# Will this change to a Trainium2 kernel pass its check?

The kernel runs 3 model parts in a row (bertl, mixerl, mpt1b) on the 8 cores of one Trainium2 chip. It is written with Tile and Bass and kept as a source tree under src/, which a build step joins into one file. The check builds it, runs it in the instruction-level simulator with the race detector on, and compares the outputs with a reference. The source before the change passes.

## The change

~~~diff
--- a/src/bertl/attention.py
+++ b/src/bertl/attention.py
@@ -1,7 +1,8 @@
 from itertools import chain
-from src.bertl import inproj, probs, scores
+from src.bertl import inproj, probs, residual, scores
 from src.common.order import run, weave
 from src.common.section import Section
+FLIP_AT = 1
 def columns(k):
     nc, a, s = k.nc, k.a, k.s
     out = a.bank(7)[:, :22]
@@ -26,33 +27,43 @@
     other = scores.both(k, 0, ((0, 4), (4, 1)))
     weave(flips((6, 7, 8, 9), False), other)
     scores.rows(k) if k.rows_due else None
-    weave(inproj.queries_keys(k, 1, 0), other)
+    weave(chain(inproj.project(k, "wq", 1, 0, 128), inproj.project(k, "wk", 1, 0, 320)), other)
     run(other)
-    scores.rows(k)
-    run(inproj.queries_keys(k, 1, 320, dve=True))
+    run(inproj.project(k, "wk", 1, 320, 320, dve=True))
     while k.rows_due:
         scores.rows(k)
     k.max_banks = (6, 7, 2, 3)
-    other = scores.both(k, 1, ((0, 1), (1, 4)))
+    other = scores.both(k, 1, ((0, 1),))
     weave(inproj.values(k, 0), other)
     scores.rows(k)
-    weave(inproj.values(k, 1), other)
-    k.max_banks = (6, 7)
-    return other
-def attention(k):
+    run(inproj.values(k, 1))
+def group_a(k):
     a = k.a
     with Section(k, "attention") as s:
-        steps = probs.pipeline(k, project(k))
-        while next(steps) < 2:
-            pass
+        project(k)
+        residual.own(k)
+        k.turns = 1
+        run(probs.pipeline(k, (0, 1, 2), inproj.project(k, "wq", 1, 128, 512, dve=True)))
         s.ends(s.dve.last(), a["mixA"])
-        run(steps)
+        k.max_banks = (6, 7, 0, 1, 2, 3, 4, 5, 0, 1)
+        run(scores.maxima(k, 1, 1, 4))
         names = [f"x{j}" for j in range(10)] + [f"p{i}" for i in range(4)]
-        names += ["xT0", "xT1", "ident", "wq", "wk", "wv", "vecs0", "cols0", "q0", "q1", "k0", "k1", "v", "bv", "nm", "part", "neg", "ls", "rec"]
-        for line in (s.pe, s.act, s.dve):
+        names += ["xT0", "xT1", "ident", "ones", "wq", "wk", "wv", "vecs0", "cols0", "q0", "q1", "k0", "k1", "v", "bv", "nm", "part", "neg", "ls", "rec"]
+        leave(k, names)
+def leave(k, names):
+    a, s = k.a, k.s
+    for line in (s.pe, s.act, s.dve):
+        if line.last():
             s.ends(line.last(), *(a[n] for n in names))
-        for bank in range(0, 8, 2):
-            s.ends(k.free[bank], a.pairs[bank // 2])
-            s.ends(k.free[bank + 1], a.pairs[bank // 2])
-        s.ends(s.dve.last(), a["mixB"], a["ones"])
+    for bank in range(8):
+        for mark in k.free[bank] if isinstance(k.free[bank], list) else [k.free[bank]]:
+            if mark:
+                s.ends(mark, a.pairs[bank // 2])
+def group_b(k, flip):
+    with Section(k, "group_b") as s:
+        for i in probs.pipeline(k, (3,)):
+            if i == FLIP_AT:
+                flip(k)
+        s.ends(s.dve.last(), k.a["mixB"])
+        leave(k, ["ident", "q0", "q1", "k0", "k1", "v", "ls", "rec", *(f"p{i}" for i in range(4))])
 
--- a/src/bertl/inproj.py
+++ b/src/bertl/inproj.py
@@ -25,30 +25,31 @@
 def turn(k):
     k.turns += 1
     return 4 + k.turns % 2
+def project(k, w, b, c0, n, dve=False):
+    nc, a, s = k.nc, k.a, k.s
+    cols, i = slice(b * 640 + c0, b * 640 + c0 + n), turn(k)
+    bank = a.bank(i)[:, :n]
+    s.pe.wait(k.free[i], *(k.xt_ready[5 * b + j] for j in range(c0 // 128, (c0 + n + 127) // 128)))
+    for f in range(8):
+        mm = nc.tensor.matmul(bank, lhsT=a[w][:, f, :], rhs=a[f"xT{b}"][:, f, c0 : c0 + n], start=f == 0, stop=f == 7)
+        if f in (2, 5):
+            yield
+    full, k.free[i] = s.pe.mark(mm), []
+    for h in range(2):
+        hp = slice(64 * h, 64 * h + 64)
+        col = a["cols0"][hp, COL["b_" + w[1]] : COL["b_" + w[1]] + 1]
+        line = s.dve if h and dve else s.act
+        line.wait(full)
+        if h and dve:
+            inst = nc.vector.tensor_scalar(out=a[w[1] + "1"][hp, cols], in0=bank[hp], scalar1=col, scalar2=None, op0=ALU.add)
+        else:
+            inst = nc.scalar.activation(out=a[f"{w[1]}{h}"][hp, cols], in_=bank[hp], func=ACT.Identity, bias=col)
+        k.free[i].append(line.mark(inst))
+        k.qk_ready.setdefault((b, h), []).append(k.free[i][-1])
+    yield
 def queries_keys(k, b, c0, dve=False):
-    nc, a, s = k.nc, k.a, k.s
-    cols = slice(b * 640 + c0, b * 640 + c0 + 320)
-    for w, bias, out in (("wq", "b_q", "q"), ("wk", "b_k", "k")):
-        i = turn(k)
-        bank = a.bank(i)[:, :320]
-        s.pe.wait(k.free[i], *(m for j in range(5 if c0 else 3) for m in k.xt_ready[5 * b + j]))
-        for n in range(8):
-            mm = nc.tensor.matmul(bank, lhsT=a[w][:, n, :], rhs=a[f"xT{b}"][:, n, c0 : c0 + 320], start=n == 0, stop=n == 7)
-            if n in (2, 5):
-                yield
-        full = s.pe.mark(mm)
-        for h in range(2):
-            hp = slice(64 * h, 64 * h + 64)
-            col = a["cols0"][hp, COL[bias] : COL[bias] + 1]
-            line = s.dve if h and dve else s.act
-            line.wait(full)
-            if h and dve:
-                inst = nc.vector.tensor_scalar(out=a[out + "1"][hp, cols], in0=bank[hp], scalar1=col, scalar2=None, op0=ALU.add)
-            else:
-                inst = nc.scalar.activation(out=a[f"{out}{h}"][hp, cols], in_=bank[hp], func=ACT.Identity, bias=col)
-            k.qk_ready[b, h] = line.mark(inst)
-        k.free[i] = [k.qk_ready[b, 0], k.qk_ready[b, 1]]
-        yield
+    for w in ("wq", "wk"):
+        yield from project(k, w, b, c0, 320, dve)
 def values(k, b):
     nc, a, s = k.nc, k.a, k.s
     for t0, n in ((0, 4), (4, 1)):
--- a/src/bertl/outproj.py
+++ b/src/bertl/outproj.py
@@ -1,12 +1,14 @@
 from src.bertl.config import COL, EPS, GROUPS, ROWS
+from src.bertl.scores import rows
 from src.common import norms
 from src.common.ctx import ALU
 from src.common.flip import flip_rows
 from src.common.section import Section
-def _project(k, g):
+def _project(k, g, between=lambda: None):
     nc, a, s = k.nc, k.a, k.s
     rows, pair, marks = GROUPS[g][1], ROWS[g][3], []
     for n in range(2):
+        between() if n else None
         bank = a.pairs[pair][:rows, n, :]
         for r in range(8):
             mm = nc.tensor.matmul(bank, lhsT=a["recv" + g][:, r, :], rhs=a["wo"][:, r, n * 512 : (n + 1) * 512], start=r == 0, stop=r == 7)
@@ -31,26 +33,28 @@
         marks.append(norms.center(k, s.dve, a["nrm" + g][:, c], a[sn][:rows, c], mean, r, m))
     s.ends(marks[1], a["xb" + g], a[sn], a[f"ln{i}"])
     return marks
-def _flip(k, g, normed):
+def flip(k, g):
     a, s = k.a, k.s
     rows, pair = GROUPS[g][1], ROWS[g][3]
     x1T = a["x1T" + g]
     out = (lambda f: x1T[:, :, f, :]) if g == "A" else (lambda f: x1T[:, f, :])
-    for m in flip_rows(k, a["nrm" + g][:], rows, pair, [(slice(0, rows), out)], a["cols0"], COL["g_a"], COL["b_a"], *normed)[0]:
+    for m in flip_rows(k, a["nrm" + g][:], rows, pair, [(slice(0, rows), out)], a["cols0"], COL["g_a"], COL["b_a"])[0]:
         s.ends(m, x1T, a.pairs[pair], a["cols0"])
     s.ends(s.pe.last(), a["nrm" + g], a["ident"])
-def first(k):
-    with Section(k, "first"):
-        made = _project(k, "A")
-        normed = _norm(k, "A", made)
-        m = _project(k, "B")[1]
-        k.s.ends(m, k.a.pairs[ROWS["B"][3]])
-        _flip(k, "A", normed)
-def norm_b(k):
-    with Section(k, "norm_b"):
-        m = _norm(k, "B", [None, None])[1]
-        k.s.ends(m, k.a["nrmB"], k.a.pairs[ROWS["B"][3]])
+def project_a(k):
+    a = k.a
+    with Section(k, "project_a") as s:
+        made = _project(k, "A", lambda: rows(k, bank=2))
+        s.ends(k.free[2], a["q0"], a["q1"], a.pairs[1])
+        s.ends(s.pe.last(), a["nm"], a["ident"])
+        m = _norm(k, "A", made)[1]
+        s.ends(m, a["nrmA"], a.pairs[ROWS["A"][3]])
+def project_b(k):
+    a = k.a
+    with Section(k, "project_b") as s:
+        m = _norm(k, "B", _project(k, "B"))[1]
+        s.ends(m, a["nrmB"], a.pairs[ROWS["B"][3]])
 def flip_b(k):
     with Section(k, "flip_b"):
-        _flip(k, "B", [])
+        flip(k, "B")
 
--- a/src/bertl/plan.py
+++ b/src/bertl/plan.py
@@ -3,12 +3,12 @@
     "part": (4384, (128, 10, 2, 2), F32, 0, 1),
     "bv": (4544, (128, 128), BF, 0, 0),
     "neg": (4800, (128, 10, 2), F32, 0, 0),
-    "wo": (34816, (128, 8, 1024), BF, 0, 1),
+    "wo": (34816, (128, 8, 1024), BF, 0, 2),
     "hidB": (38912, (128, 4, 4, 128), BF, 3, 3),
     "wu": (51200, (128, 8, 512), BF, 0, 3),
     "wd": (59392, (128, 4, 1024), BF, 0, 3),
     "recvA": (86016, (128, 8, 96), BF, 0, 1),
-    "recvB": (87552, (128, 8, 64), BF, 0, 1),
+    "recvB": (87552, (128, 8, 64), BF, 0, 2),
     "y0B": (86016, (64, 1024), BF, 4, 5),
     "allxA0": (88576, (128, 8, 8, 48), BF, 0, 2),
     "allxA1": (94720, (128, 8, 8, 48), BF, 0, 2),
@@ -32,7 +32,7 @@
     "mixA": (176640, (128, 8, 96), BF, 0, 1),
     "mixB": (178176, (128, 8, 64), BF, 0, 1),
     "xbA": (183808, (96, 1024), F32, 0, 1),
-    "xbB": (187904, (64, 1024), F32, 0, 1),
+    "xbB": (187904, (64, 1024), F32, 0, 2),
     "xoA": (202240, (96, 1024), BF, 0, 1),
     "xoB": (204288, (64, 1024), BF, 0, 1),
     "nrmB": (192000, (64, 1024), BF, 1, 2),
--- a/src/bertl/probs.py
+++ b/src/bertl/probs.py
@@ -1,8 +1,7 @@
-from src.bertl.scores import rows
 from src.common.ctx import ACT, ALU
 from src.common.order import run
 LAG = 2
-CHUNKS = ((0, 0, 3, "A", 0, 1), (0, 3, 2, "A", 3, 1), (1, 0, 1, "A", 5, 0), (1, 1, 4, "B", 0, 0))
+CHUNKS = ((0, 0, 3, "A", 0, 1, 4), (0, 3, 2, "A", 3, 1, 6), (1, 0, 1, "A", 5, 0, 4), (1, 1, 4, "B", 0, 0, 4))
 def score(k, c, r):
     nc, a, s = k.nc, k.a, k.s
     b, t0, n = CHUNKS[c][:3]
@@ -20,8 +19,8 @@
     return e, slot
 def add(k, c, r, e, slot):
     nc, a, s = k.nc, k.a, k.s
-    b, _, n = CHUNKS[c][:3]
-    w, bank = n * 128, 4 + 2 * (c % 2)
+    b, _, n, _, _, _, bank = CHUNKS[c]
+    w = n * 128
     s.pe.wait(e, k.free[bank], k.free[bank + 1], k.v_ready[b])
     for h in range(2):
         lhsT = a["v"][:, 5 * b + r, 128 * h : 128 * h + 128]
@@ -29,18 +28,13 @@
     k.p_free[slot] = k.summed = s.pe.mark(mm)
 def divide(k, c):
     nc, a, s = k.nc, k.a, k.s
-    _, _, n, group, m0, _ = CHUNKS[c]
-    w, bank = n * 128, 4 + 2 * (c % 2)
+    _, _, n, group, m0, _, bank = CHUNKS[c]
+    w = n * 128
     b0, b1, ls, rec = a.bank(bank)[:, :w], a.bank(bank + 1)[:, :w], a["ls"][:, :w], a["rec"][:, :w]
-    if c == 1:
-        s.dve.wait(k.summed, k.rec_free)
-        nc.vector.reciprocal(out=rec[0:64], in_=b0[64:128])
-        e = s.dve.mark(nc.vector.reciprocal(out=rec[64:128], in_=b1[0:64]))
-    else:
-        s.act.wait(k.summed, k.rec_free)
-        nc.scalar.activation(out=ls[0:64], in_=b0[64:128], func=ACT.Ln)
-        s.act.wait(s.act.mark(nc.scalar.activation(out=ls[64:128], in_=b1[0:64], func=ACT.Ln)))
-        e = s.act.mark(nc.scalar.activation(out=rec, in_=ls, func=ACT.Exp, scale=-1.0))
+    s.act.wait(k.summed, k.rec_free)
+    nc.scalar.activation(out=ls[0:64], in_=b0[64:128], func=ACT.Ln)
+    s.act.wait(s.act.mark(nc.scalar.activation(out=ls[64:128], in_=b1[0:64], func=ACT.Ln)))
+    e = s.act.mark(nc.scalar.activation(out=rec, in_=ls, func=ACT.Exp, scale=-1.0))
     view = "p (j s q) -> p j s q"
     out = a["mix" + group][:].rearrange("p s (j q) -> p j s q", q=16)[:, m0 : m0 + n]
     s.dve.wait(e)
@@ -48,23 +42,19 @@
         hp = slice(64 * h, 64 * h + 64)
         i0, i1 = (x[hp].rearrange(view, s=8, q=16) for x in (src, rec))
         k.free[bank + h] = k.rec_free = s.dve.mark(nc.vector.tensor_tensor(out=out[hp], in0=i0, in1=i1, op=ALU.mult))
-def pipeline(k, maxima):
-    steps = [(c, r) for c in range(len(CHUNKS)) for r in range(5)]
-    made, due, done = [], {}, -1
+def pipeline(k, chunks, other=iter(())):
+    steps = [(c, r) for c in chunks for r in range(5)]
+    made, due = [], {}
     for i in range(len(steps) + LAG):
         if i < len(steps):
             made.append(score(k, *steps[i]))
-        if i < 3:
-            run(maxima, 2 if i < 2 else None)
+        run(other, 1)
         if i >= LAG:
             c, r = steps[i - LAG]
             add(k, c, r, *made[i - LAG])
             if r == 4:
-                due[i + CHUNKS[c][5]] = c
-        if i == 3:
-            rows(k, bank=6)
+                due[min(i + CHUNKS[c][5], len(steps) + LAG - 1)] = c
         if i in due:
-            done = due[i]
-            divide(k, done)
-        yield done
+            divide(k, due[i])
+        yield i
 
--- a/src/bertl/residual.py
+++ b/src/bertl/residual.py
@@ -2,13 +2,13 @@
 from src.common import norms
 from src.common.ctx import ALU
 from src.common.section import Section
-def residual(k):
-    a, v = k.a, k.nc.vector
-    with Section(k, "residual") as s:
-        for n in "AB":
-            m = s.dve.mark(v.tensor_tensor(out=a["xb" + n][:], in0=a["xo" + n][:], in1=a["r_bo"][: GROUPS[n][1]], op=ALU.add))
-        m = s.dve.mark(v.tensor_tensor(out=a["r_bab"][:], in0=a["r_ba"][:], in1=a["r_bd"][:], op=ALU.add))
-        s.ends(m, *(a[n] for n in ("xbA", "xbB", "xoA", "xoB", "r_bo", "r_bab", "r_ba", "r_bd")))
+def own(k):
+    a, s, v = k.a, k.s, k.nc.vector
+    for n in "AB":
+        m = s.dve.mark(v.tensor_tensor(out=a["xb" + n][:], in0=a["xo" + n][:], in1=a["r_bo"][: GROUPS[n][1]], op=ALU.add))
+        s.ends(m, a["xb" + n], a["xo" + n], a["r_bo"])
+    m = s.dve.mark(v.tensor_tensor(out=a["r_bab"][:], in0=a["r_ba"][:], in1=a["r_bd"][:], op=ALU.add))
+    s.ends(m, a["r_bab"], a["r_ba"], a["r_bd"])
 def keep(k, g):
     a = k.a
     rows = GROUPS[g][1]
--- a/src/bertl/scores.py
+++ b/src/bertl/scores.py
@@ -2,11 +2,13 @@
 from src.common.ctx import ALU, AX
 def maxima(k, b, i0, n):
     nc, a, s = k.nc, k.a, k.s
+    k.max_at = 0
     tiles = slice(5 * b + i0, 5 * b + i0 + n)
     keys = b * 640
     for i in range(n + 1):
         for h in range(2):
-            c = k.max_banks[(2 * i + h) % len(k.max_banks)]
+            c = k.max_banks[k.max_at % len(k.max_banks)]
+            k.max_at += 1
             bank = a.bank(c)
             s.pe.wait(k.free[c], k.qk_ready[b, h])
             for t in range(n) if i == n else (i,):
@@ -30,15 +32,14 @@
 def rows(k, bank=None):
     nc, a, s = k.nc, k.a, k.s
     b, i0, n, neg = k.rows_due.pop(0)
-    i = bank or turn(k)
+    i = turn(k) if bank is None else bank
     s.pe.wait(k.free[i], neg)
     for t in range(n):
         mm = nc.tensor.matmul(a.bank(i)[:, t * 128 : (t + 1) * 128], lhsT=a["nm"][:, 5 * b + i0 + t, :], rhs=a["ident"][:], start=True, stop=True)
-    line, copy = (s.dve, nc.vector.tensor_copy) if bank else (s.act, nc.scalar.copy)
-    line.wait(s.pe.mark(mm))
+    s.act.wait(s.pe.mark(mm))
     cols = slice((5 * b + i0) * 128, (5 * b + i0 + n) * 128)
-    copy(out=a["q0"][64:66, cols], in_=a.bank(i)[64:66, : n * 128])
-    k.free[i] = line.mark(copy(out=a["q1"][0:2, cols], in_=a.bank(i)[0:2, : n * 128]))
+    nc.scalar.copy(out=a["q0"][64:66, cols], in_=a.bank(i)[64:66, : n * 128])
+    k.free[i] = s.act.mark(nc.scalar.copy(out=a["q1"][0:2, cols], in_=a.bank(i)[0:2, : n * 128]))
     for t in range(5 * b + i0, 5 * b + i0 + n):
         k.row_ready[t] = k.free[i]
 def both(k, b, parts):
--- a/src/schedule.py
+++ b/src/schedule.py
@@ -3,7 +3,7 @@
 from src.bertl import loads as bertl_loads
 from src.bertl import outproj, residual, secondnorm
 from src.bertl import plan as bertl_plan
-from src.bertl.attention import attention
+from src.bertl.attention import group_a, group_b
 from src.common import consts, mlp, plan, stream
 from src.common.arena import Arena, plan_of
 from src.common.ctx import BF, Ctx
@@ -52,34 +52,33 @@
 def first_link(k):
     a = k.a
     with Link(k, "attention", 4, [a[n][:] for n in ("recvA", "recvB", "allxA0", "allxA1")]) as link:
-        attention(k)
+        group_a(k)
         link.scatter(a["recvA"][:], a["mixA"][:], "R p S t -> S p R t")
+        outproj.project_a(k)
+        group_b(k, lambda k: outproj.flip(k, "A"))
+        for c in range(2):
+            link.gather(a[f"allxA{c}"][:], a["x1TA"][:, c], "R p k t -> S p R k t", hold=c == 0)
         k.nc.scalar.preload_act_table_set("gelu_apprx_tanh_and_others")
         link.scatter(a["recvB"][:], a["mixB"][:], "R p S t -> S p R t")
-        residual.residual(k)
-        warm(k, 8, 0)
-        outproj.first(k)
-        consts.columns(k, "vecs1", "cols1", 0)
-        warm(k, 24, 0)
-        for c in range(2):
-            link.gather(a[f"allxA{c}"][:], a["x1TA"][:, c], "R p k t -> S p R k t", hold=c == 0)
 def second_link(k):
     a = k.a
     outs = [a[n][:] for n in ("allxB", *(f"rp{j}" for j in range(6)), "ht", "ot")]
     with Link(k, "tokens", 10, [*outs, k.every[0][0:768, :]]) as link:
-        outproj.norm_b(k)
+        residual.keep(k, "A")
+        consts.columns(k, "vecs1", "cols1", 0)
         mpt1b_loads.up(k)
         for m in range(4):
             up(k, "wu", "allxA0", "hidA0", m, "bertl")
-        outproj.flip_b(k)
-        link.gather(a["allxB"][:], a["x1TB"][:], "R p k t -> S p R k t")
-        residual.keep(k, "A")
         for j in range(6):
             down(k, "wd", f"hidA{j // 3}", j % 3, f"part{j}")
             send_part(k, link, f"rp{j}", f"part{j}")
+            if j == 0:
+                outproj.project_b(k)
             for m in range(2 * j, 2 * j + 2) if j < 2 else ():
                 up(k, "wu", "allxA1", "hidA1", m, "bertl")
             if j == 2:
+                outproj.flip_b(k)
+                link.gather(a["allxB"][:], a["x1TB"][:], "R p k t -> S p R k t")
                 residual.keep(k, "B")
         up(k, "wu", "allxB", "hidB", 0, "bertl")
         for tiles in ([0, 1, 2, 3], [4], [5]):
~~~

## Review

No result is printed yet; the change reorders attention, the output projection and the first two links. What order of sections, links and exchanges does schedule.py fix before and after the changed part?

~~~text
$ cat -n src/schedule.py | sed -n '1,80p'
1	from itertools import islice
2	from src.bertl import config as bertl
3	from src.bertl import loads as bertl_loads
4	from src.bertl import outproj, residual, secondnorm
5	from src.bertl import plan as bertl_plan
6	from src.bertl.attention import attention
7	from src.common import consts, mlp, plan, stream
8	from src.common.arena import Arena, plan_of
9	from src.common.ctx import BF, Ctx
10	from src.common.exchange import Link
11	from src.common.output import copy_out, rows_out, send_piece, store_pieces
12	from src.common.section import Sems
13	from src.common.warm import warm
14	from src.mixerl import channelnorm, finish, tokenmix, tokennorm
15	from src.mixerl import config as mixerl
16	from src.mixerl import loads as mixerl_loads
17	from src.mixerl import plan as mixerl_plan
18	from src.mpt1b import config as mpt1b
19	from src.mpt1b import finish as mpt1b_finish
20	from src.mpt1b import fold, norm
21	from src.mpt1b import loads as mpt1b_loads
22	from src.mpt1b import plan as mpt1b_plan
23	def run(tc, ins, outs):
24	    k = Ctx(tc, ins, outs)
25	    k.a = Arena(tc.nc, plan_of([plan.PLAN, bertl_plan.PLAN, mixerl_plan.PLAN, mpt1b_plan.PLAN]))
26	    k.sems, k.stream = Sems(tc), stream.Stream(k)
27	    k.every = [tc.nc.dram_tensor(f"every{i}", list(o.shape), BF) for i, o in enumerate(outs)]
28	    with tc.manual_schedule():
29	        tc.nc.scalar.preload_act_table_set("natural_log_exp_and_others")
30	        bertl_loads.head(k)
31	        consts.matrices(k)
32	        bertl_loads.value_bias(k)
33	        bertl_loads.own_rows(k)
34	        k.stream.use(stream.BODY)
35	        bertl_loads.rest(k)
36	        bertl_loads.vectors(k, "vecs1", mixerl.VECS)
37	        mixerl_loads.weights(k)
38	        k.pid = tc.nc.sync.partition_id()
39	        first_link(k)
40	        second_link(k)
41	        third_link(k)
42	        fourth_link(k)
43	def up(k, w, x, hid, m, layer):
44	    k.stream.drip()
45	    cols, col = ("cols0", bertl.COL["b_up"]) if layer == "bertl" else ("cols1", mixerl.COL["b_c0up"])
46	    mlp.up(k, k.a[w], k.a[x], k.a[hid], m, k.a[cols], col)
47	def down(k, w, hid, j, part):
48	    k.stream.drip()
49	    mlp.down(k, k.a[w], k.a[hid], j, k.a[part])
50	def send_part(k, link, dst, src):
51	    link.scatter(k.a[dst][:], k.a[src][:], "R (S q) n -> S (R q) n", S=8)
52	def first_link(k):
53	    a = k.a
54	    with Link(k, "attention", 4, [a[n][:] for n in ("recvA", "recvB", "allxA0", "allxA1")]) as link:
55	        attention(k)
56	        link.scatter(a["recvA"][:], a["mixA"][:], "R p S t -> S p R t")
57	        k.nc.scalar.preload_act_table_set("gelu_apprx_tanh_and_others")
58	        link.scatter(a["recvB"][:], a["mixB"][:], "R p S t -> S p R t")
59	        residual.residual(k)
60	        warm(k, 8, 0)
61	        outproj.first(k)
62	        consts.columns(k, "vecs1", "cols1", 0)
63	        warm(k, 24, 0)
64	        for c in range(2):
65	            link.gather(a[f"allxA{c}"][:], a["x1TA"][:, c], "R p k t -> S p R k t", hold=c == 0)
66	def second_link(k):
67	    a = k.a
68	    outs = [a[n][:] for n in ("allxB", *(f"rp{j}" for j in range(6)), "ht", "ot")]
69	    with Link(k, "tokens", 10, [*outs, k.every[0][0:768, :]]) as link:
70	        outproj.norm_b(k)
71	        mpt1b_loads.up(k)
72	        for m in range(4):
73	            up(k, "wu", "allxA0", "hidA0", m, "bertl")
74	        outproj.flip_b(k)
75	        link.gather(a["allxB"][:], a["x1TB"][:], "R p k t -> S p R k t")
76	        residual.keep(k, "A")
77	        for j in range(6):
78	            down(k, "wd", f"hidA{j // 3}", j % 3, f"part{j}")
79	            send_part(k, link, f"rp{j}", f"part{j}")
80	            for m in range(2 * j, 2 * j + 2) if j < 2 else ():
~~~

The diff imports Section from src/common/section.py. How does a Section turn ends and marks into waits, and what does line.last() return when an engine has issued nothing?

~~~text
$ cat -n src/common/section.py | sed -n '1,47p'
1	class Line:
2	    def __init__(self, section, eng, sem):
3	        self.section, self.eng, self.sem, self.n, self.seen = section, eng, sem, 0, {}
4	    def mark(self, inst):
5	        inst.then_inc(self.sem, 1)
6	        self.n += 1
7	        return self, self.n
8	    def wait(self, *marks):
9	        for m in marks:
10	            if isinstance(m, list):
11	                self.wait(*m)
12	            elif m is not None and m[0].section is self.section and self.seen.get(m[0], 0) < m[1]:
13	                self.eng.wait_ge(m[0].sem, m[1])
14	                self.seen[m[0]] = m[1]
15	    def last(self):
16	        return (self, self.n) if self.n else None
17	class Sems:
18	    def __init__(self, tc):
19	        names = ("pe", "act", "dve", "pool")
20	        self.sets = [{n: tc.alloc_semaphore(f"{n}_{i}") for n in names} for i in range(3)]
21	        self.turn = 0
22	    def take(self):
23	        self.turn += 1
24	        return self.sets[self.turn % len(self.sets)]
25	class Section:
26	    def __init__(self, k, name):
27	        self.k, self.name = k, name
28	    def __enter__(self):
29	        nc, sems = self.k.nc, self.k.sems.take()
30	        self.pe = Line(self, nc.tensor, sems["pe"])
31	        self.act = Line(self, nc.scalar, sems["act"])
32	        self.dve = Line(self, nc.vector, sems["dve"])
33	        self.pool = Line(self, nc.gpsimd, sems["pool"])
34	        self.done = {}
35	        self.k.s = self
36	        self.guard = self.k.tc.tile_critical(name=self.name, done=self.done)
37	        self.guard.__enter__()
38	        return self
39	    def ends(self, mark, *tensors):
40	        if mark[0].section is self:
41	            self.done.setdefault((mark[0].sem, mark[1]), []).extend(t[:] for t in tensors)
42	    def __exit__(self, *exc):
43	        if exc[0] is None:
44	            for line in (self.pe, self.act, self.dve, self.pool):
45	                if line.n:
46	                    self.done.setdefault((line.sem, line.n), [])
47	        return self.guard.__exit__(*exc)
~~~

Which byte ranges and lifetimes does bertl/plan.py give to wo, recvB, xbB, nrmB, mixB and the attention tiles?

~~~text
$ cat -n src/bertl/plan.py | sed -n '1,59p'
1	from src.common.ctx import BF, F32
2	PLAN = {
3	    "part": (4384, (128, 10, 2, 2), F32, 0, 1),
4	    "bv": (4544, (128, 128), BF, 0, 0),
5	    "neg": (4800, (128, 10, 2), F32, 0, 0),
6	    "wo": (34816, (128, 8, 1024), BF, 0, 1),
7	    "hidB": (38912, (128, 4, 4, 128), BF, 3, 3),
8	    "wu": (51200, (128, 8, 512), BF, 0, 3),
9	    "wd": (59392, (128, 4, 1024), BF, 0, 3),
10	    "recvA": (86016, (128, 8, 96), BF, 0, 1),
11	    "recvB": (87552, (128, 8, 64), BF, 0, 1),
12	    "y0B": (86016, (64, 1024), BF, 4, 5),
13	    "allxA0": (88576, (128, 8, 8, 48), BF, 0, 2),
14	    "allxA1": (94720, (128, 8, 8, 48), BF, 0, 2),
15	    "allxB": (100864, (128, 8, 8, 64), BF, 1, 3),
16	    "xT0": (129536, (128, 8, 640), BF, 0, 0),
17	    "xT1": (139776, (128, 8, 640), BF, 0, 0),
18	    "s": (133632, (128, 1024), F32, 1, 3),
19	    "t": (137728, (128, 1024), F32, 1, 3),
20	    "s2": (141824, (128, 1024), F32, 1, 4),
21	    "x1TA": (145920, (128, 2, 8, 48), BF, 1, 1),
22	    "t2": (145920, (128, 1024), F32, 2, 4),
23	    "wq": (150016, (128, 8, 128), BF, 0, 0),
24	    "wk": (152064, (128, 8, 128), BF, 0, 0),
25	    "wv": (154112, (128, 8, 128), BF, 0, 0),
26	    "q0": (156160, (128, 1280), BF, 0, 1),
27	    "q1": (158720, (128, 1280), BF, 0, 1),
28	    "k0": (161280, (128, 1280), BF, 0, 1),
29	    "k1": (163840, (128, 1280), BF, 0, 1),
30	    "v": (168960, (128, 10, 256), BF, 0, 1),
31	    "nm": (174080, (128, 10, 128), BF, 0, 1),
32	    "mixA": (176640, (128, 8, 96), BF, 0, 1),
33	    "mixB": (178176, (128, 8, 64), BF, 0, 1),
34	    "xbA": (183808, (96, 1024), F32, 0, 1),
35	    "xbB": (187904, (64, 1024), F32, 0, 1),
36	    "xoA": (202240, (96, 1024), BF, 0, 1),
37	    "xoB": (204288, (64, 1024), BF, 0, 1),
38	    "nrmB": (192000, (64, 1024), BF, 1, 2),
39	    "nrmA": (196096, (96, 1024), BF, 1, 1),
40	    "r_bab": (198144, (96, 1024), F32, 0, 2),
41	    "x1TB": (202240, (128, 8, 64), BF, 2, 2),
42	    "hidA0": (203264, (128, 4, 3, 128), BF, 2, 2),
43	    "hidA1": (206336, (128, 4, 3, 128), BF, 2, 2),
44	    "y0A": (209408, (96, 1024), BF, 2, 4),
45	}
46	for _i, _n in enumerate(("bo", "ga", "ba", "gm", "bm", "bd")):
47	    PLAN["r_" + _n] = (67584 + 2048 * _i, (96, 1024), BF, 0, 4 if _n in ("gm", "bm") else 2)
48	for _i in range(4):
49	    PLAN[f"p{_i}"] = (109056 + 2048 * _i, (128, 2, 512), BF, 1, 1)
50	PLAN["ls"] = (117248, (128, 512), F32, 1, 1)
51	PLAN["rec"] = (119296, (128, 512), F32, 1, 1)
52	for _j in range(10):
53	    PLAN[f"x{_j}"] = (109056 + 2048 * _j, (128, 1024), BF, 0, 0)
54	for _j in range(6):
55	    PLAN[f"part{_j}"] = (109056 + 2048 * _j, (128, 1024), BF, 2, 3)
56	    PLAN[f"rp{_j}"] = (121344 + 2048 * _j, (128, 1024), BF, 1, 3)
57	for _j in range(4):
58	    PLAN[f"part{6 + _j}"] = (43008 + 2048 * _j, (128, 1024), BF, 3, 4)
59	    PLAN[f"rp{6 + _j}"] = (100864 + 2048 * _j, (128, 1024), BF, 4, 4)
~~~

How does the arena use the two lifetime numbers of a plan entry, and how are PSUM banks and pairs placed?

~~~text
$ cat -n src/common/arena.py | sed -n '1,37p'
1	from src.common.ctx import BF, F32
2	BASE = 16512
3	SIZE = 212800
4	BYTES = {BF: 2, F32: 4}
5	def plan_of(layers):
6	    plan = {}
7	    for rows in layers:
8	        for name, row in rows.items():
9	            assert name not in plan, name
10	            plan[name] = row
11	    return plan
12	def check(plan):
13	    spans = []
14	    for name, (off, shape, dt, first, last) in plan.items():
15	        size = BYTES[dt]
16	        for n in shape[1:]:
17	            size *= n
18	        assert off % 32 == 0 and off + size <= SIZE, (name, off, size)
19	        spans.append((off, off + size, first, last, name))
20	    spans.sort()
21	    for i, (lo, hi, first, last, name) in enumerate(spans):
22	        for lo2, hi2, first2, last2, name2 in spans[i + 1 :]:
23	            if lo2 >= hi:
24	                break
25	            assert last < first2 or last2 < first, f"{name} [{lo}, {hi}) and {name2} [{lo2}, {hi2}) share bytes in one phase"
26	class Arena:
27	    def __init__(self, nc, plan):
28	        check(plan)
29	        self.nc, self.plan, self.placed = nc, plan, {}
30	        self.pairs = [nc.alloc_psum_tensor(f"pair{i}", [128, 2, 512], F32) for i in range(4)]
31	    def __getitem__(self, name):
32	        if name not in self.placed:
33	            off, shape, dt, _, _ = self.plan[name]
34	            self.placed[name] = self.nc.alloc_sbuf_tensor_at(name, list(shape), dt, offset=BASE + off)
35	        return self.placed[name]
36	    def bank(self, i):
37	        return self.pairs[i // 2][:, i % 2, :]
~~~

section.py showed that Line.wait skips marks of another section, so cross-section order rests on Section.ends. Which accesses do maxima, rows and both make in scores.py?

~~~text
$ cat -n src/bertl/scores.py | sed -n '1,46p'
1	from src.bertl.inproj import turn
2	from src.common.ctx import ALU, AX
3	def maxima(k, b, i0, n):
4	    nc, a, s = k.nc, k.a, k.s
5	    tiles = slice(5 * b + i0, 5 * b + i0 + n)
6	    keys = b * 640
7	    for i in range(n + 1):
8	        for h in range(2):
9	            c = k.max_banks[(2 * i + h) % len(k.max_banks)]
10	            bank = a.bank(c)
11	            s.pe.wait(k.free[c], k.qk_ready[b, h])
12	            for t in range(n) if i == n else (i,):
13	                lhsT = a[f"q{h}"][:, (5 * b + i0 + t) * 128 : (5 * b + i0 + t + 1) * 128]
14	                kh = a[f"k{h}"]
15	                out, rhs = (bank, kh[:, keys : keys + 512]) if i < n else (bank[:, t * 128 : (t + 1) * 128], kh[:, keys + 512 : keys + 640])
16	                mm = nc.tensor.matmul(out, lhsT=lhsT, rhs=rhs, start=True, stop=True)
17	            s.dve.wait(s.pe.mark(mm))
18	            if i < n:
19	                out, src = a["part"][:, 5 * b + i0 + i, 1 - h, 0:1], bank
20	            else:
21	                out, src = a["part"][:, tiles, 1 - h, 1], bank[:, : n * 128].rearrange("p (t r) -> p t r", t=n)
22	            k.free[c] = last = s.dve.mark(nc.vector.tensor_reduce(out=out, in_=src, axis=AX.X, op=ALU.max))
23	            yield
24	    s.dve.wait(last)
25	    neg, cols = a["neg"][:, tiles], a["nm"][:, tiles, :].rearrange("p t (h z) -> p t h z", h=2)
26	    high, low = cols[:, :, :, 0], cols[:, :, :, 1]
27	    s.dve.wait(s.dve.mark(nc.vector.tensor_reduce(out=neg, in_=a["part"][:, tiles], axis=AX.X, op=ALU.max, negate=True)))
28	    s.dve.wait(s.dve.mark(nc.vector.tensor_copy(out=high, in_=neg)))
29	    k.rows_due.append((b, i0, n, s.dve.mark(nc.vector.tensor_tensor(out=low, in0=neg, in1=high, op=ALU.subtract))))
30	def rows(k, bank=None):
31	    nc, a, s = k.nc, k.a, k.s
32	    b, i0, n, neg = k.rows_due.pop(0)
33	    i = bank or turn(k)
34	    s.pe.wait(k.free[i], neg)
35	    for t in range(n):
36	        mm = nc.tensor.matmul(a.bank(i)[:, t * 128 : (t + 1) * 128], lhsT=a["nm"][:, 5 * b + i0 + t, :], rhs=a["ident"][:], start=True, stop=True)
37	    line, copy = (s.dve, nc.vector.tensor_copy) if bank else (s.act, nc.scalar.copy)
38	    line.wait(s.pe.mark(mm))
39	    cols = slice((5 * b + i0) * 128, (5 * b + i0 + n) * 128)
40	    copy(out=a["q0"][64:66, cols], in_=a.bank(i)[64:66, : n * 128])
41	    k.free[i] = line.mark(copy(out=a["q1"][0:2, cols], in_=a.bank(i)[0:2, : n * 128]))
42	    for t in range(5 * b + i0, 5 * b + i0 + n):
43	        k.row_ready[t] = k.free[i]
44	def both(k, b, parts):
45	    for i0, n in parts:
46	        yield from maxima(k, b, i0, n)
~~~

plan.py gave first and last phases for p0 to p3, ls and rec as 1. In probs.py before the change, which engines touch p, ls, rec, v and the banks, and which waits guard them?

~~~text
$ cat -n src/bertl/probs.py | sed -n '1,69p'
1	from src.bertl.scores import rows
2	from src.common.ctx import ACT, ALU
3	from src.common.order import run
4	LAG = 2
5	CHUNKS = ((0, 0, 3, "A", 0, 1), (0, 3, 2, "A", 3, 1), (1, 0, 1, "A", 5, 0), (1, 1, 4, "B", 0, 0))
6	def score(k, c, r):
7	    nc, a, s = k.nc, k.a, k.s
8	    b, t0, n = CHUNKS[c][:3]
9	    w = n * 128
10	    cols = slice((5 * b + t0) * 128, (5 * b + t0 + n) * 128)
11	    keys = slice((5 * b + r) * 128, (5 * b + r + 1) * 128)
12	    i = k.pair_turn = (k.pair_turn + 1) % 2
13	    slot = k.p_turn = (k.p_turn + 1) % 4
14	    s.pe.wait(k.free[2 * i], k.free[2 * i + 1], *(k.row_ready[5 * b + t] for t in range(t0, t0 + n)))
15	    for h in range(2):
16	        mm = nc.tensor.matmul(a.pairs[i][:, h, :w], lhsT=a[f"k{h}"][:, keys], rhs=a[f"q{h}"][:, cols], start=True, stop=True)
17	    s.act.wait(s.pe.mark(mm), k.p_free[slot])
18	    e = s.act.mark(nc.scalar.activation(out=a[f"p{slot}"][:, :, :w], in_=a.pairs[i][:, :, :w], func=ACT.Exp, scale=0.125))
19	    k.free[2 * i] = k.free[2 * i + 1] = e
20	    return e, slot
21	def add(k, c, r, e, slot):
22	    nc, a, s = k.nc, k.a, k.s
23	    b, _, n = CHUNKS[c][:3]
24	    w, bank = n * 128, 4 + 2 * (c % 2)
25	    s.pe.wait(e, k.free[bank], k.free[bank + 1], k.v_ready[b])
26	    for h in range(2):
27	        lhsT = a["v"][:, 5 * b + r, 128 * h : 128 * h + 128]
28	        mm = nc.tensor.matmul(a.bank(bank + h)[:, :w], lhsT=lhsT, rhs=a[f"p{slot}"][:, h, :w], start=r == 0, stop=r == 4)
29	    k.p_free[slot] = k.summed = s.pe.mark(mm)
30	def divide(k, c):
31	    nc, a, s = k.nc, k.a, k.s
32	    _, _, n, group, m0, _ = CHUNKS[c]
33	    w, bank = n * 128, 4 + 2 * (c % 2)
34	    b0, b1, ls, rec = a.bank(bank)[:, :w], a.bank(bank + 1)[:, :w], a["ls"][:, :w], a["rec"][:, :w]
35	    if c == 1:
36	        s.dve.wait(k.summed, k.rec_free)
37	        nc.vector.reciprocal(out=rec[0:64], in_=b0[64:128])
38	        e = s.dve.mark(nc.vector.reciprocal(out=rec[64:128], in_=b1[0:64]))
39	    else:
40	        s.act.wait(k.summed, k.rec_free)
41	        nc.scalar.activation(out=ls[0:64], in_=b0[64:128], func=ACT.Ln)
42	        s.act.wait(s.act.mark(nc.scalar.activation(out=ls[64:128], in_=b1[0:64], func=ACT.Ln)))
43	        e = s.act.mark(nc.scalar.activation(out=rec, in_=ls, func=ACT.Exp, scale=-1.0))
44	    view = "p (j s q) -> p j s q"
45	    out = a["mix" + group][:].rearrange("p s (j q) -> p j s q", q=16)[:, m0 : m0 + n]
46	    s.dve.wait(e)
47	    for h, src in enumerate((b0, b1)):
48	        hp = slice(64 * h, 64 * h + 64)
49	        i0, i1 = (x[hp].rearrange(view, s=8, q=16) for x in (src, rec))
50	        k.free[bank + h] = k.rec_free = s.dve.mark(nc.vector.tensor_tensor(out=out[hp], in0=i0, in1=i1, op=ALU.mult))
51	def pipeline(k, maxima):
52	    steps = [(c, r) for c in range(len(CHUNKS)) for r in range(5)]
53	    made, due, done = [], {}, -1
54	    for i in range(len(steps) + LAG):
55	        if i < len(steps):
56	            made.append(score(k, *steps[i]))
57	        if i < 3:
58	            run(maxima, 2 if i < 2 else None)
59	        if i >= LAG:
60	            c, r = steps[i - LAG]
61	            add(k, c, r, *made[i - LAG])
62	            if r == 4:
63	                due[i + CHUNKS[c][5]] = c
64	        if i == 3:
65	            rows(k, bank=6)
66	        if i in due:
67	            done = due[i]
68	            divide(k, done)
69	        yield done
~~~

arena.py showed four PSUM pairs of two banks. In inproj.py before the change, which marks are set in xt_ready, qk_ready and free, and with what shapes?

~~~text
$ cat -n src/bertl/inproj.py | sed -n '1,71p'
1	from src.bertl.config import COL
2	from src.common.ctx import ACT, ALU
3	def flip_tile(k, j, dve=True):
4	    nc, a, s = k.nc, k.a, k.s
5	    x, out = a[f"x{j}"], a[f"xT{j // 5}"]
6	    c = slice(j % 5 * 128, (j % 5 + 1) * 128)
7	    k.xt_ready[j] = []
8	    for half in range(2):
9	        i = 2 * (j % 2) + half
10	        bank = a.bank(i)
11	        s.pe.wait(k.free[i])
12	        for n in range(4):
13	            f = 4 * half + n
14	            mm = nc.tensor.matmul(bank[:, n * 128 : (n + 1) * 128], lhsT=x[:, f::8], rhs=a["ident"][:], start=True, stop=True)
15	        full = s.pe.mark(mm)
16	        src, dst = bank.rearrange("p (n t) -> p n t", n=4), out[:, 4 * half : 4 * half + 4, c]
17	        if half and dve:
18	            s.dve.wait(full)
19	            k.free[i] = s.dve.mark(nc.vector.tensor_copy(out=dst, in_=src))
20	        else:
21	            s.act.wait(full)
22	            k.free[i] = s.act.mark(nc.scalar.copy(out=dst, in_=src))
23	        k.xt_ready[j].append(k.free[i])
24	        yield
25	def turn(k):
26	    k.turns += 1
27	    return 4 + k.turns % 2
28	def queries_keys(k, b, c0, dve=False):
29	    nc, a, s = k.nc, k.a, k.s
30	    cols = slice(b * 640 + c0, b * 640 + c0 + 320)
31	    for w, bias, out in (("wq", "b_q", "q"), ("wk", "b_k", "k")):
32	        i = turn(k)
33	        bank = a.bank(i)[:, :320]
34	        s.pe.wait(k.free[i], *(m for j in range(5 if c0 else 3) for m in k.xt_ready[5 * b + j]))
35	        for n in range(8):
36	            mm = nc.tensor.matmul(bank, lhsT=a[w][:, n, :], rhs=a[f"xT{b}"][:, n, c0 : c0 + 320], start=n == 0, stop=n == 7)
37	            if n in (2, 5):
38	                yield
39	        full = s.pe.mark(mm)
40	        for h in range(2):
41	            hp = slice(64 * h, 64 * h + 64)
42	            col = a["cols0"][hp, COL[bias] : COL[bias] + 1]
43	            line = s.dve if h and dve else s.act
44	            line.wait(full)
45	            if h and dve:
46	                inst = nc.vector.tensor_scalar(out=a[out + "1"][hp, cols], in0=bank[hp], scalar1=col, scalar2=None, op0=ALU.add)
47	            else:
48	                inst = nc.scalar.activation(out=a[f"{out}{h}"][hp, cols], in_=bank[hp], func=ACT.Identity, bias=col)
49	            k.qk_ready[b, h] = line.mark(inst)
50	        k.free[i] = [k.qk_ready[b, 0], k.qk_ready[b, 1]]
51	        yield
52	def values(k, b):
53	    nc, a, s = k.nc, k.a, k.s
54	    for t0, n in ((0, 4), (4, 1)):
55	        i = turn(k)
56	        bank = a.bank(i)
57	        s.pe.wait(k.free[i], *(m for j in range(5) for m in k.xt_ready[5 * b + j]))
58	        for t in range(n):
59	            for f in range(8):
60	                lhsT = a[f"xT{b}"][:, f, (t0 + t) * 128 : (t0 + t + 1) * 128]
61	                out = bank[:, t * 128 : (t + 1) * 128]
62	                nc.tensor.matmul(out, lhsT=lhsT, rhs=a["wv"][:, f, :], start=f == 0, stop=False)
63	            mm = nc.tensor.matmul(out, lhsT=a["ones"][:], rhs=a["bv"][:], start=False, stop=True)
64	            if t < n - 1:
65	                yield
66	        s.act.wait(s.pe.mark(mm))
67	        src = bank[:, : n * 128].rearrange("p (t h e) -> p t h e", t=n, h=2)
68	        dst = a["v"][:, 5 * b + t0 : 5 * b + t0 + n, :].rearrange("p t (x e) -> p t x e", x=4)[:, :, 0:4:3, :]
69	        k.free[i] = s.act.mark(nc.scalar.copy(out=dst, in_=src))
70	        k.v_ready[b] = k.free[i]
71	        yield
~~~

The plan stretches wo, recvB and xbB to phase 2, and schedule.py line 25 joins the mpt1b plan to it: which of its entries lie on those bytes, and which phases do they hold?

~~~text
$ grep -rnE . src/mpt1b/plan.py
1:from src.common.ctx import BF, F32
2:PLAN = {
3:    "odd": (6144, (16, 2, 1024), BF, 4, 5),
4:    "palln": (127488, (128, 8, 8, 32), BF, 4, 5),
5:    "fold0": (137728, (128, 512), F32, 4, 4),
6:    "fold1": (139776, (128, 512), F32, 4, 4),
7:    "phid": (96768, (128, 8, 2, 128), BF, 5, 5),
8:    "pn": (117248, (96, 1024), BF, 5, 5),
9:    "pnT": (119296, (128, 8, 32), BF, 5, 5),
10:}
11:for _i, _at in enumerate((187904, 196096, 51200, 59392)):
12:    PLAN[f"pwd{_i}"] = (_at, (128, 8, 512), BF, 4, 5)
13:for _i in range(2):
14:    PLAN[f"pwu{_i}"] = (150016 + 16384 * _i, (128, 16, 512), BF, 2, 5)
15:for _i in range(8):
16:    PLAN[f"prp{_i}"] = (100864 + 1024 * _i, (128, 512), BF, 5, 5)
17:    PLAN[f"ppart{_i}"] = (109056 + 1024 * _i, (128, 512), BF, 5, 5)
18:    PLAN[f"y2_{_i}"] = (67584 + 1024 * _i, (16, 512), BF, 5, 5)
~~~

schedule.py line 25 also joins the mixerl plan. Does an entry of that file share bytes with wo from 34816, recvB from 87552 or xbB from 187904 in phase 2?

~~~text
$ cat -n src/mixerl/plan.py | sed -n '1,27p'
1	from src.common.ctx import BF, F32
2	PLAN = {
3	    "wtu": (6144, (128, 6, 512), BF, 0, 3),
4	    "wtd": (12288, (128, 4, 768), BF, 0, 3),
5	    "cwu": (18432, (128, 8, 512), BF, 0, 4),
6	    "cwd": (26624, (128, 4, 1024), BF, 0, 4),
7	    "r_gt": (79872, (96, 1024), BF, 0, 4),
8	    "r_bt": (81920, (96, 1024), BF, 0, 4),
9	    "r_bcd": (83968, (96, 1024), BF, 0, 4),
10	    "ht": (4544, (128, 6, 128), BF, 1, 3),
11	    "ot": (194048, (96, 1024), BF, 1, 3),
12	    "x1m": (183808, (96, 1024), F32, 3, 4),
13	    "h": (187904, (96, 1024), BF, 3, 3),
14	    "h1": (189952, (128, 4, 128), BF, 3, 3),
15	    "o2": (190976, (128, 6, 128), BF, 3, 3),
16	    "n1": (196096, (96, 1024), BF, 3, 3),
17	    "n1T0": (206848, (128, 8, 64), BF, 3, 4),
18	    "n1T1": (207872, (128, 8, 32), BF, 3, 4),
19	    "alln0": (88576, (128, 8, 8, 64), BF, 3, 4),
20	    "alln1": (96768, (128, 8, 8, 32), BF, 3, 4),
21	    "mhid0": (109056, (128, 4, 4, 128), BF, 4, 4),
22	    "mhid1": (113152, (128, 4, 2, 128), BF, 4, 4),
23	    "y1": (204800, (96, 1024), BF, 4, 5),
24	}
25	for _j, _at in enumerate((67584, 69632, 71680, 77824, 133632, 135680)):
26	    PLAN[f"mpart{_j}"] = (115200 + 2048 * _j, (128, 1024), BF, 4, 4)
27	    PLAN[f"mrp{_j}"] = (_at, (128, 1024), BF, 4, 4)
~~~

No plan entry printed shares phase-2 bytes with wo, recvB or xbB. schedule.py showed Link taking a count of 4 and gather a hold flag. Before and after the change the order of scatters and gathers differs: what do Link, scatter, gather and hold do in exchange.py?

~~~text
$ grep -rnE . src/common/exchange.py
1:from src.common import layout
2:class Link:
3:    def __init__(self, k, name, sends, outs):
4:        self.k, self.name, self.n = k, name, 0
5:        self.guard = k.tc.collective(replica_groups=layout.GROUPS, shared_outs=outs, sems=sends)
6:    def __enter__(self):
7:        self.cc = self.guard.__enter__()
8:        self.k.link = self
9:        return self
10:    def __exit__(self, *exc):
11:        assert exc[0] or self.n == len(self.cc.sems), (self.name, self.n)
12:        return self.guard.__exit__(*exc)
13:    def take(self):
14:        self.n += 1
15:        return self.cc.sems[self.n - 1]
16:    def _send(self, out, in_, hold, **word):
17:        sem = self.take()
18:        inc = self.cc.remote_dma_broadcast_einops(out, in_, remote_sem=sem, **word)
19:        self.cc.wait_inc(sem, inc, acquire=[out], block_collective=hold)
20:    def scatter(self, out, in_, pattern, hold=False, **sizes):
21:        self._send(out, in_, hold, rearrange=pattern, sizes=sizes or None)
22:    def gather(self, out, in_, pattern, hold=False, **sizes):
23:        self._send(out, in_, hold, repeat=pattern, sizes=sizes or None)
~~~

exchange.py passes hold as block_collective to wait_inc. outproj.py indexes ROWS[g][3] as the PSUM pair of a group. Which pair do groups A and B use in config.py, and which statistics tile?

~~~text
$ cat -n src/bertl/config.py | sed -n '1,8p'
1	TILES = 10
2	BLOCK = 5
3	GROUPS = {"A": (range(6), 96), "B": (range(6, 10), 64)}
4	EPS = 1e-5
5	VECS = (("bertl_b_q", 1), ("bertl_b_k", 1), ("bertl_b_up", 4), ("bertl_g_a", 8), ("bertl_b_a", 8))
6	COL = {"b_q": 0, "b_k": 1, "b_up": 2, "g_a": 6, "b_a": 14}
7	ROWS = {"A": ("s", "t", 0, 3), "B": ("s2", "t2", 1, 2)}
8	SUMS = 3
~~~

config.py put A on pair 3 and B on pair 2. pipeline calls run(other, 1) and project calls weave; bank 4 is safe if the generator has set its marks in k.free before add, so the exact step count of run(other, 1) matters. What does order.py do for n equal to 1 and for an exhausted generator?

~~~text
$ cat -n src/common/order.py | sed -n '1,10p'
1	_END = object()
2	def run(steps, n=None):
3	    while n is None or n > 0:
4	        if next(steps, _END) is _END:
5	            return
6	        if n is not None:
7	            n -= 1
8	def weave(steps, other, ratio=1):
9	    while next(steps, _END) is not _END:
10	        run(other, ratio)
~~~

order.py answered: run(other, 1) takes one step and stops quietly at the end. Project yields three times, so its bank 4 marks are set at step 2 before add. mlp.py's bodies and Tile's ordering inside a collective were not read. Does the changed kernel pass the check?

## Verdict

1. The change splits attention into group_a, project_a and group_b, sends scatter B after both A gathers, and moves project_b into second_link. Old order came from marks inside one Section; Line.wait (section.py 8-14) now skips foreign marks, so the changed code lists tensors in done through ends.
2. Lists: group_a ends q, k, v, nm, p, ls, rec and its pairs; own ends xb, xo and r_ rows. project_a ends q0, q1 and pair 1 on the ACT mark after both row copies, which group_b's scores need. nrmA and pair 3 end on DVE before flip.
3. Banks: turns=1 gives the query projection bank 4. Its third step comes at i=2 before add, which waits k.free[4]. Chunk 0 divides at i=7, chunk 2 first adds at i=12. The last maxima wait k.free and the appended qk_ready. In group_b, scores use pairs 0 and 1, add pair 2, flip pair 3 (config.py 7).
4. Bytes: wo, recvB and xbB to phase 2 meet hidB, part6 to part9, h, h1 and o2 in phase 3 and y0B and pwd0 in phase 4, so arena.py 25 holds.
5. rows_due is filled: values yields five times, the one-tile maxima four, so the fifth step appends.
6. Heaviest risk: the held gather now stands ahead of scatter B. Each core issues the same order and nothing ahead needs recvB, so no cycle was found. mlp.py's pair choice stays unread.

Forecast: passes.

## The check

~~~text
tile_stack_bertl_mixerl_mpt1b.py: 40 modules, 1306 lines
Relative error of output 0 in the simulator: 3.098e-03
Relative error of output 1 in the simulator: 4.708e-03
Relative error of output 2 in the simulator: 5.436e-03
1 passed
~~~

## What the pass rests on

The check passed with all three outputs inside the tolerance. The weightiest guard looks like the ACT mark that project_a gives q0 and q1. Do the changed ends lines in outproj.py stand as in the diff, each once?

~~~text
$ grep -rnE 'ends\(|between|Section\(' src/bertl/outproj.py
7:def _project(k, g, between=lambda: None):
11:        between() if n else None
16:    s.ends(marks[1], a["recv" + g], a["wo"])
34:    s.ends(marks[1], a["xb" + g], a[sn], a[f"ln{i}"])
42:        s.ends(m, x1T, a.pairs[pair], a["cols0"])
43:    s.ends(s.pe.last(), a["nrm" + g], a["ident"])
46:    with Section(k, "project_a") as s:
48:        s.ends(k.free[2], a["q0"], a["q1"], a.pairs[1])
49:        s.ends(s.pe.last(), a["nm"], a["ident"])
51:        s.ends(m, a["nrmA"], a.pairs[ROWS["A"][3]])
54:    with Section(k, "project_b") as s:
56:        s.ends(m, a["nrmB"], a.pairs[ROWS["B"][3]])
58:    with Section(k, "flip_b"):
~~~

The break would leave q0 and q1 without an order from ACT to PE. Which library lines name RaceCondition or the race detector?

~~~text
$ grep -rnE 'RaceCondition|race detect|race_detect|happens.before|vector.clock' lib/concourse
(library or docs, not printed)
~~~

outproj.py line 48 holds the ends call on k.free[2], and it stands once; race_detector.pyi names RaceCondition and SemaphoreRace, but those lines did not show how the detector judges. If line 48 gives q0 and q1 the PE mark instead of the ACT mark, does the run report a race on them?

In project_a, rows lets ACT copy the maxima rows of tiles 6 to 9 into q0 and q1. The first score of group_b reads those columns on PE, in another Section, where Line.wait skips the row_ready marks. The ACT mark in ends at outproj.py line 48 then tells Tile when q0 and q1 are finished. With the last PE mark in its place, PE need not wait for the ACT copies: the score's pair 0 is free since group_a, so a data race on q0 or q1 is likely.

~~~diff
--- a/src/bertl/outproj.py
+++ b/src/bertl/outproj.py
@@ -45,7 +45,8 @@
     a = k.a
     with Section(k, "project_a") as s:
         made = _project(k, "A", lambda: rows(k, bank=2))
-        s.ends(k.free[2], a["q0"], a["q1"], a.pairs[1])
+        s.ends(k.free[2], a.pairs[1])
+        s.ends(s.pe.last(), a["q0"], a["q1"])
         s.ends(s.pe.last(), a["nm"], a["ident"])
         m = _norm(k, "A", made)[1]
         s.ends(m, a["nrmA"], a.pairs[ROWS["A"][3]])
~~~

Data race: the build should pass, and the race detector should raise RaceCondition for the PE read of q0 or q1 in group_b's first score against the ACT copy in project_a's rows.

~~~text
tile_stack_bertl_mixerl_mpt1b.py: 40 modules, 1307 lines
E   concourse.bass_interp.WorkerRaceCondition: Worker process crashed during simulation: 1 (exit code 1), 2 (exit code 1), 3 (exit code 1), 4 (exit code 1), 5 (exit code 1), 6 (exit code 1), 7 (exit code 1), 8 (exit code 1)
E   Worker 1 raised bass_rust.RaceCondition: Single-core race (core 0)
E   READ(timed_kernel/q0_179) without proper synchronization with prior op WRITE(timed_kernel/q0_179) which is Activation instruction #64, but this READ is only synchronized with Activation instructions through #63.
E   Prior Instruction I-1094 : ACT TensorCopy wait:S[dve_1]>=1 out=[dt.bfloat16@timed_kernel/q0_179_set+82688:[[1280, 2], [1, 512]]] in=[dt.float32@pair1_set+65536:[[1024, 2], [1, 512]]]  layer=timed_kernel
E   Current Instruction I-1137 :  PE Matmult wait:S[pe_0]>=3 out=[dt.float32@pair0_set:[[1024, 128], [1, 512]]] in=[dt.bfloat16@timed_kernel/q0_179_set+768:[[1280, 128], [1, 512]], dt.bfloat16@timed_kernel/k0_181_set+640:[[1280, 128], [1, 128]]] start_tensor_calc=True stop_tensor_calc=True tile_size=(128, 128) tile_position=(0, 0)  layer=timed_kernel
E   Prior WRITE AP: PhysicalAccessPattern(ap=[[1280, 2], [1, 512]], offset=82688, dtype=dt.bfloat16, dynamic_ap_info=None, memref='timed_kernel/q0_179', memsetref='timed_kernel/q0_179_set', shape_register=None, bass_ap=None)
E   Current READ AP: PhysicalAccessPattern(ap=[[1280, 128], [1, 512]], offset=768, dtype=dt.bfloat16, dynamic_ap_info=None, memref='timed_kernel/q0_179', memsetref='timed_kernel/q0_179_set', shape_register=None, bass_ap=None)
E   Shadow view of prior WRITE:695
E   Shadow view of current READ:705
E   Prior Instruction Traceback:
E     File "test_sim_stack_bertl_mixerl_mpt1b.py", line 1161, in test_tile_stack_bertl_mixerl_mpt1b
E       _rtest()
E     File "test_sim_stack_bertl_mixerl_mpt1b.py", line 867, in test_tile_stack_bertl_mixerl_mpt1b
E       _ret = tile_stack_bertl_mixerl_mpt1b_kernel(tc, ins, outs)
E     File "src/main.py:6, in tile_stack_bertl_mixerl_mpt1b_kernel
E       schedule__run(tc, ins, outs)
E     File "src/schedule.py:39, in schedule__run
E       schedule__first_link(k)
E     File "src/schedule.py:57, in schedule__first_link
E       bertl_outproj__project_a(k)
E     File "src/bertl/outproj.py:47, in bertl_outproj__project_a
E       made = bertl_outproj___project(k, "A", lambda: bertl_scores__rows(k, bank=2))
E     File "src/bertl/outproj.py:11, in bertl_outproj___project
E       between() if n else None
E     File "src/bertl/outproj.py:47, in <lambda>
E       made = bertl_outproj___project(k, "A", lambda: bertl_scores__rows(k, bank=2))
E     File "src/bertl/scores.py:41, in bertl_scores__rows
E       nc.scalar.copy(out=a["q0"][64:66, cols], in_=a.bank(i)[64:66, : n * 128])
E   Current Instruction Traceback:
E     File "test_sim_stack_bertl_mixerl_mpt1b.py", line 1161, in test_tile_stack_bertl_mixerl_mpt1b
E       _rtest()
E     File "test_sim_stack_bertl_mixerl_mpt1b.py", line 867, in test_tile_stack_bertl_mixerl_mpt1b
E       _ret = tile_stack_bertl_mixerl_mpt1b_kernel(tc, ins, outs)
E     File "src/main.py:6, in tile_stack_bertl_mixerl_mpt1b_kernel
E       schedule__run(tc, ins, outs)
E     File "src/schedule.py:39, in schedule__run
E       schedule__first_link(k)
E     File "src/schedule.py:58, in schedule__first_link
E       bertl_attention__group_b(k, lambda k: bertl_outproj__flip(k, "A"))
E     File "src/bertl/attention.py:64, in bertl_attention__group_b
...
E     File "src/bertl/probs.py:15, in bertl_probs__score
E       mm = nc.tensor.matmul(a.pairs[i][:, h, :w], lhsT=a[f"k{h}"][:, keys], rhs=a[f"q{h}"][:, cols], start=True, stop=True)
E   caused by RuntimeError: in instruction I-1137: OpDebugInfo(OpDebugInfoData { op_name: None, tensorizer_id: None, filename: Some("tile_stack_bertl_mixerl_mpt1b.py"), lineno: Some(177), bass_funcname: Some("bertl_probs__score"), kernel_name: Some("test_tile_stack_bertl_mixerl_mpt1b:timed_kernel"), 
E   (The other workers' errors are in this exception's `raised`, and on stderr.)
1 failed
~~~

## Why

In the changed kernel, `rows` in src/bertl/scores.py runs inside `project_a`: ACT copies the maxima rows of tiles 6 to 9 into q0 and q1, and `group_b`'s scores read them on PE. `Line.wait` in src/common/section.py skips marks from another Section, so the `row_ready` marks no longer order that read. Line 48 of src/bertl/outproj.py does, by listing q0 and q1 under the ACT mark of the second copy. With q0 and q1 listed under a PE mark instead, the printed error was a RaceCondition on q0, between the ACT copy and a score matmul. The runs do not isolate the bank choices, the moved sends or the longer plan phases. To carry away: the score's read held when ordered behind a mark set by the engine that copied the rows, and failed when the listed mark was PE's.

Read before the verdict: src/schedule.py:1-80, src/common/section.py:1-47, src/bertl/plan.py:1-59, src/common/arena.py:1-37, src/bertl/scores.py:1-46, src/bertl/probs.py:1-69, src/bertl/inproj.py:1-71, src/mixerl/plan.py:1-27, src/bertl/config.py:1-8, src/common/order.py:1-10.
